# Will this change to a Trainium2 kernel pass its check?

The kernel runs 3 model parts in a row (falcon3, mt5d, qwen306) on the 8 cores of one Trainium2 chip. It is written with Tile and Bass and kept as a source tree under src/, which a build step joins into one file. The check builds it, runs it in the instruction-level simulator with the race detector on, and compares the outputs with a reference. The source before the change passes.

## The change

~~~diff
--- a/src/mt5d/cross.py
+++ b/src/mt5d/cross.py
@@ -1,6 +1,6 @@
 from src.common import norms, softmax
 from src.common.kernel import ACT, ALU, X, ds
-from src.mt5d import attention, memory, out
+from src.mt5d import attention, out
 from src.mt5d.config import DIM, GROUPS, HALVES, OWN, SCALE
 PARTS = (((0, 1), 0, 6), ((2, 3), 0, 6), ((4, 5), 0, 6), (tuple(range(6)), 6, 2))
 BANKS = (0, 1, 2, 7)
@@ -109,14 +109,11 @@
     read, factor = norms.power(k, p.small[:, R + 1:R + 2], k.bank[5][:, 0:1], DIM, sums(k, 1, k.bank[5], [late, factor]))
     k.P.wait(q_in, read, kept[2])
     ready.append(shifted(k, 2, reduced(k, 2, scores(k, 2)), factor))
-    values = memory.values(k, 6, 0, 4)
     own(k, kept)
     done = [exps(k, g, ready[g]) for g in range(3)]
     turn = lambda g: attention.turned(k, p.cp[g], p.cpT[g], [(g, 0, k.V, k.dve.tensor_copy)] + [(3 + g, 2, k.A, k.act.copy)] * (g == 2), done[g])
     weigh = lambda g: attention.weighed(k, g, p.cv, p.cpT[g], 640, turns[g])
-    turns = [turn(0)]
-    memory.take_values(k, 6, 0, 4, values, k.V, k.dve.tensor_copy)
-    turns.append(turn(1))
+    turns = [turn(0), turn(1)]
     k.P.wait(*p.cv_in)
     weighs = [weigh(0)]
     turns.append(turn(2))
--- a/src/mt5d/load.py
+++ b/src/mt5d/load.py
@@ -24,10 +24,9 @@
     for i, name in enumerate("qkv"):
         head_columns(k, name)
         beside(i)
+def cross_attention(k):
+    memory_columns(k, "ck")
+    memory_columns(k, "cv")
+    head_columns(k, "cq")
     plain(k, "wo", "w_o")
-def cross_attention(k):
-    memory(k)
-    memory_columns(k, "ck")
-    head_columns(k, "cq")
-    memory_columns(k, "cv")
 
--- a/src/schedule.py
+++ b/src/schedule.py
@@ -65,7 +65,9 @@
         down.first(k)
         down.product(k, (4, 5))
         m_load.self_attention(k, lambda i: load.down(k, 1, 4, ((0,), (1,), (2, 3))[i]))
-        load.down(k, 2, 4)
+        k.w.hold(p.bank_free[0], p.bank_free[1])
+        k.w.depth = 4
+        m_load.memory(k)
     down.send(k)
 def mt5d(k):
     p = k.m
@@ -84,16 +86,16 @@
         down.product(k, (9,))
     qkv.send_factors(k)
     with Section(k):
-        down.product(k, (7, 10))
+        memory.turn(k, range(5), (4, 5, 6, 7, 4))
     with Section(k):
         m_attention.run(k)
     mix = m_attention.send(k)
     with Section(k):
         qkv.gained(k, ("wcq",), "mt5d_g_c")
         cross.residual(k)
-        memory.turn(k, range(5), (3, 4, 5, 6, 3))
         memory.keys(k, (4, 5))
-        memory.take_values(k, 6, 4, 5, memory.values(k, 6, 4, 5), k.V, k.dve.tensor_copy)
+        memory.take_values(k, 6, 0, 4, memory.values(k, 6, 0, 4), k.A, k.act.copy)
+        memory.take_values(k, 3, 4, 5, memory.values(k, 3, 4, 5), k.V, k.dve.tensor_copy)
         reduce.copy(k)
         q_attention.zeros(k)
         q_qkv.gains(k)
@@ -107,44 +109,46 @@
         m_load.paired(k, "gate", "w_gate")
         m_load.paired(k, "up", "w_up")
         m_load.plain(k, "down", "w_down")
+        load.down(k, 2, 4)
         q_load.keys(k, 4, 8)
         k.w.hold(p.wo_free)
         q_load.front(k, "q")
         out.parts(k, "wco", (0, 1, 2, 5))
     out.send(k)
     with Section(k):
-        k.turner.run(k, 7, (4, 6, 7))
-        down.product(k, (11, 12))
+        k.turner.run(k, 6, (4, 6, 7))
+        down.product(k, (7, 10, 11))
     with Section(k):
         out.take(k, 5, p.x[:])
         p.norm.begin(p.x[:], "mt5d_g_m", p.x_in, p.h)
-        down.product(k, (13,), by_dve=True)
+        down.product(k, (12,), by_dve=True)
     qkv.send(k, p.h)
     with Section(k):
         k.w.hold(p.norm.factors(k.bank[6]))
         q_load.front(k, "kv")
         q_load.values(k, 0, 2)
         tables(k, GELU)
-        down.product(k, (14, 15))
+        down.product(k, (13, 14))
     qkv.send_factors(k)
     with Section(k):
-        k.turner.run(k, 6, (4, 5, 7))
-    with Section(k):
-        m_ffn.run(k)
+        k.turner.run(k, 7, (4, 5, 7))
+    with Section(k):
+        k.w.hold(m_ffn.run(k))
+        q_load.values(k, 2, 4)
     m_ffn.send_next(k)
     out.send(k)
 def qwen306(k):
     p = k.q
     with Section(k):
         tables(k, LN_EXP)
-        k.turner.run(k, 3, (4, 5, 6))
+        k.turner.run(k, 3, (0, 1, 2))
+        down.product(k, (15,))
     down.send_rest(k, 160, 368)
     with Section(k):
         q_qkv.take_x(k, 4)
         k.w.hold(p.x_arrived)
-        q_load.values(k, 2, 8)
+        q_load.values(k, 4, 8)
         q_load.rest(k)
-        q_load.plain(k, "down", "w_down")
         warm(k, 7, 4)
         q_qkv.run(k, 4, 5, 6, 3)
         warm(k, 7, 5)
@@ -155,6 +159,8 @@
         q_ffn.parts(k, p.wo, p.mix, 2, 2, p.part[0], p.mix_in, p.w_in["wo"])
     q_ffn.send(k, p.sum1, p.part[0])
     with Section(k):
+        k.w.hold_sent(p.part[0])
+        q_load.plain(k, "down", "w_down")
         reduce.rows(k, (5, 6), reduce.take(k, 1, y0))
         m_reduce.run(k, (3, 4))
     y0_in = reduce.send(k)
~~~

## Review

The diff moves down.product, memory.turn, memory.values and load calls between the Sections of src/schedule.py. What is the full order of Sections, loads, turner runs and products in that file before the change?

~~~text
$ cat -n src/schedule.py | sed -n '1,80p'
1	from src.common.consts import Consts
2	from src.common.exchange import Exchange
3	from src.common.kernel import Kernel
4	from src.common.lines import Section
5	from src.common.norms import Columns
6	from src.common.warm import warm
7	from src.falcon3 import attention, down, ffn, front, load, plan, reduce, wo
8	from src.mt5d import attention as m_attention, config as m_config, cross, ffn as m_ffn, load as m_load, memory, out, plan as m_plan, qkv, reduce as m_reduce
9	from src.qwen306 import attention as q_attention, cache, config as q_config, ffn as q_ffn, load as q_load, plan as q_plan, qkv as q_qkv
10	LN_EXP, SILU, GELU = "natural_log_exp_and_others", "silu_and_others", "gelu_apprx_tanh_and_others"
11	def tables(k, name):
12	    k.act.preload_act_table_set(name)
13	def falcon3(k):
14	    p = k.f
15	    with Section(k):
16	        tables(k, LN_EXP)
17	        k.w.depth = 6
18	        load.x(k)
19	        k.c.make(k)
20	        load.gain(k)
21	        load.turn_rows(k)
22	        k.c.load(k)
23	        k.rank = k.pool.partition_id()
24	        load.own_x(k)
25	        k.c.load_core(k)
26	        load.qkv(k)
27	        k.sp_rank = k.sp.partition_id()
28	        k.head = k.sp_rank % m_config.ACTIVE
29	        load.wo(k)
30	        load.gate_up(k, 0, "gate")
31	        k.c.make_rest(k)
32	        front.run(k)
33	    attention.send(k, 0)
34	    with Section(k):
35	        attention.second(k)
36	    attention.send(k, 1)
37	    with Section(k):
38	        k.c.turn_cols(k, k.bank[6])
39	        front.own_x(k)
40	        warm(k, 4, 11)
41	    for t in range(2):
42	        with Section(k):
43	            if t == 0:
44	                k.w.hold_sent(p.mix[1])
45	                load.gate_up(k, 0, "up", 0, 1)
46	            wo.run(k, t)
47	        wo.send(k, t)
48	    with Section(k):
49	        wo.squares(k)
50	        wo.residual(k)
51	        warm(k, 4, 14)
52	    wo.send_squares(k)
53	    wo.send_residual(k)
54	    with Section(k):
55	        k.w.hold_sent(p.x1g[1])
56	        k.w.depth = 4
57	        load.gate_up(k, 0, "up", 1, 2)
58	        load.gate_up(k, 1)
59	        ffn.start(k)
60	        for group in (2, 3):
61	            load.gate_up(k, group)
62	        load.down(k, 0, 4)
63	        k.w.depth = 6
64	        ffn.finish(k, lambda: tables(k, SILU))
65	        down.first(k)
66	        down.product(k, (4, 5))
67	        m_load.self_attention(k, lambda i: load.down(k, 1, 4, ((0,), (1,), (2, 3))[i]))
68	        load.down(k, 2, 4)
69	    down.send(k)
70	def mt5d(k):
71	    p = k.m
72	    with Section(k):
73	        qkv.gained(k, ("wq", "wk", "wv"), "mt5d_g_a")
74	        down.others(k, 6)
75	        down.product(k, (6,))
76	    with Section(k):
77	        tables(k, LN_EXP)
78	        p.norm.square(p.y0[:], reduce.add_up(k, 4))
79	        down.product(k, (8,), by_dve=True)
80	    qkv.send(k, p.y0)
~~~

Lines 1 to 80 gave the falcon3 order; load.down(k, 2, 4) ends its last Section at line 68. What follows from line 80, and which Sections hold the products (7, 10) to (14, 15) and the turner runs?

~~~text
$ cat -n src/schedule.py | sed -n '80,159p'
80	    qkv.send(k, p.y0)
81	    with Section(k):
82	        k.w.hold(p.norm.factors(k.bank[5]))
83	        m_load.cross_attention(k)
84	        down.product(k, (9,))
85	    qkv.send_factors(k)
86	    with Section(k):
87	        down.product(k, (7, 10))
88	    with Section(k):
89	        m_attention.run(k)
90	    mix = m_attention.send(k)
91	    with Section(k):
92	        qkv.gained(k, ("wcq",), "mt5d_g_c")
93	        cross.residual(k)
94	        memory.turn(k, range(5), (3, 4, 5, 6, 3))
95	        memory.keys(k, (4, 5))
96	        memory.take_values(k, 6, 4, 5, memory.values(k, 6, 4, 5), k.V, k.dve.tensor_copy)
97	        reduce.copy(k)
98	        q_attention.zeros(k)
99	        q_qkv.gains(k)
100	    k.x.arrive(mix, block=True)
101	    down.send_rest(k, 0, 160)
102	    with Section(k):
103	        cross.run(k)
104	        k.w.hold(p.mix_arrived)
105	        m_load.head_rows(k, "co")
106	        q_load.keys(k, 0, 4)
107	        m_load.paired(k, "gate", "w_gate")
108	        m_load.paired(k, "up", "w_up")
109	        m_load.plain(k, "down", "w_down")
110	        q_load.keys(k, 4, 8)
111	        k.w.hold(p.wo_free)
112	        q_load.front(k, "q")
113	        out.parts(k, "wco", (0, 1, 2, 5))
114	    out.send(k)
115	    with Section(k):
116	        k.turner.run(k, 7, (4, 6, 7))
117	        down.product(k, (11, 12))
118	    with Section(k):
119	        out.take(k, 5, p.x[:])
120	        p.norm.begin(p.x[:], "mt5d_g_m", p.x_in, p.h)
121	        down.product(k, (13,), by_dve=True)
122	    qkv.send(k, p.h)
123	    with Section(k):
124	        k.w.hold(p.norm.factors(k.bank[6]))
125	        q_load.front(k, "kv")
126	        q_load.values(k, 0, 2)
127	        tables(k, GELU)
128	        down.product(k, (14, 15))
129	    qkv.send_factors(k)
130	    with Section(k):
131	        k.turner.run(k, 6, (4, 5, 7))
132	    with Section(k):
133	        m_ffn.run(k)
134	    m_ffn.send_next(k)
135	    out.send(k)
136	def qwen306(k):
137	    p = k.q
138	    with Section(k):
139	        tables(k, LN_EXP)
140	        k.turner.run(k, 3, (4, 5, 6))
141	    down.send_rest(k, 160, 368)
142	    with Section(k):
143	        q_qkv.take_x(k, 4)
144	        k.w.hold(p.x_arrived)
145	        q_load.values(k, 2, 8)
146	        q_load.rest(k)
147	        q_load.plain(k, "down", "w_down")
148	        warm(k, 7, 4)
149	        q_qkv.run(k, 4, 5, 6, 3)
150	        warm(k, 7, 5)
151	        q_attention.scores(k, 4, 5, 6)
152	        y0 = reduce.sums(k, 1)
153	        q_attention.turned(k, 4, 5, 6)
154	        q_attention.mixed(k, 4)
155	        q_ffn.parts(k, p.wo, p.mix, 2, 2, p.part[0], p.mix_in, p.w_in["wo"])
156	    q_ffn.send(k, p.sum1, p.part[0])
157	    with Section(k):
158	        reduce.rows(k, (5, 6), reduce.take(k, 1, y0))
159	        m_reduce.run(k, (3, 4))
~~~

The diff calls down.product with new chunk groups in src/schedule.py, whose import at line 7 names src/falcon3/down.py. Which banks and weights does product use, and what does each chunk number mean?

~~~text
$ cat -n src/falcon3/down.py | sed -n '1,80p'
1	from src.common.tokens import pairs
2	from src.falcon3.config import DOWN, MT5
3	def move(k, i, b, full, by_dve=False):
4	    p = k.f
5	    line, copy = (k.V, k.dve.tensor_copy) if i % 2 or by_dve else (k.A, k.act.copy)
6	    line.wait(full)
7	    for at, n in ((0, 24), (24, 8)) if i >= MT5 else ((0, 24),):
8	        src = b[:, 8 * at:8 * at + 8 * n].rearrange("p (s n) -> p s n", s=8)
9	        last = copy(p.part[1][:, :, 32 * (i - MT5) + at:32 * (i - MT5) + at + n] if i >= MT5 else p.part[0][:, :, 24 * i:24 * i + 24], src)
10	    p.bank_free[i % 4] = line.up(last)
11	def matmul(k, i, j):
12	    p, n = k.f, 256 if i >= MT5 else 192
13	    part = next(g for g in range(3) if i < DOWN[g + 1])
14	    k.P.wait(p.hid_in[j], p.down_in[part][j])
15	    return k.pe.matmul(k.bank[i % 4][:, 0:n], p.down[part][:, j, pairs(i - DOWN[part])], p.hid[:, j, 0:n], start=j == 0, stop=j == 7)
16	def others(k, bank):
17	    p, b = k.f, k.bank[bank]
18	    for i in range(MT5):
19	        for j in range(8):
20	            mm = k.pe.matmul(b[:, 64 * i:64 * i + 64], p.down[0][:, j, pairs(i)], p.hid[:, j, 192:256], start=i == 0 and j == 0, stop=j == 7,
21	                             skip_group_check=True)
22	    k.A.wait(k.P.up(mm))
23	    out = p.part[1][:, :, 320:368].rearrange("p s (i n) -> p s i n", i=MT5)
24	    k.A.up(k.act.copy(out, b[:, 0:384].rearrange("p (i s n) -> p s i n", i=MT5, s=8)))
25	def first(k):
26	    p = k.f
27	    k.P.wait(*(p.bank_free[i] for i in range(4)))
28	    for j in range(8):
29	        for i in range(4):
30	            mm = matmul(k, i, j)
31	            if j == 7:
32	                move(k, i, k.bank[i], k.P.up(mm))
33	def product(k, tiles, by_dve=False):
34	    p = k.f
35	    for i in tiles:
36	        k.P.wait(p.bank_free[i % 4])
37	        for j in range(8):
38	            mm = matmul(k, i, j)
39	        move(k, i, k.bank[i % 4], k.P.up(mm), by_dve)
40	def send(k):
41	    k.x.scatter(k.f.part_in[0][:], k.f.part[0][:], "R p S f -> S p R f")
42	def send_rest(k, lo, hi):
43	    k.x.scatter(k.f.part_in[1][:, :, lo:hi], k.f.part[1][:, :, lo:hi], "R p S f -> S p R f")
~~~

src/falcon3/down.py lines 3 to 24 and 42 to 43 gave the writes of p.part[1] by tile and the sends by column range. What are MT5 and DOWN, how is part[1] placed, and which lines read or hold it?

~~~text
$ grep -rnE 'MT5\b|DOWN\b|\bpart_in\b|part\[1\]|\.part = |send_rest|hold_sent|def scatter|def arrive|part_sent|memory\.(turn|values|take_values)|p\.down\b' src
src/schedule.py:44:                k.w.hold_sent(p.mix[1])
src/schedule.py:55:        k.w.hold_sent(p.x1g[1])
src/schedule.py:94:        memory.turn(k, range(5), (3, 4, 5, 6, 3))
src/schedule.py:96:        memory.take_values(k, 6, 4, 5, memory.values(k, 6, 4, 5), k.V, k.dve.tensor_copy)
src/schedule.py:101:    down.send_rest(k, 0, 160)
src/schedule.py:141:    down.send_rest(k, 160, 368)
src/schedule.py:171:        q_ffn.parts(k, p.down, p.hid, 3, 2, p.part[1], hid, p.w_in["down"])
src/schedule.py:173:    sum2_in = k.x.to_first(p.sum2[:], lambda r: p.sum2[:, r, :], p.part[1][:])
src/schedule.py:190:    into = (*f.mix_all, *f.x1_all, f.ssq_all, f.x1_own, *f.part_in, m.h_all, m.r_all, m.mix_all, m.part_in, m.next_in, q.sum1, q.sum2)
src/qwen306/plan.py:41:        self.part = [E.take(f"q_part{i}", [128, 128], BF16, live) for i in range(2)]
src/common/stages.py:1:F_FRONT, F_ATT, F_WO, F_WO2, F_FFN, F_FFN2, F_DOWN, F_DOWN2 = range(8)
src/common/stream.py:21:    def hold_sent(self, tensor):
src/common/exchange.py:22:    def arrive(self, arrival, block=False):
src/common/exchange.py:27:    def scatter(self, dst, src, pattern):
src/mt5d/reduce.py:7:    k.V.wait(added(k, b[:, 0:144], lambda s: p.part_in[:, s, :]))
src/mt5d/cross.py:112:    values = memory.values(k, 6, 0, 4)
src/mt5d/cross.py:118:    memory.take_values(k, 6, 0, 4, values, k.V, k.dve.tensor_copy)
src/mt5d/plan.py:2:from src.common.stages import F_DOWN, F_DOWN2, F_FFN, F_FFN2, F_FRONT, M_CO, M_CROSS, M_FFN, M_MID, M_OUT, M_QKV, M_SELF, Q_ATT, Q_QKV
src/mt5d/plan.py:8:        self.mem = A.take("m_mem", [128, 5, 768], BF16, (F_DOWN, M_CROSS))
src/mt5d/plan.py:9:        self.memT = A.take("m_memT", [128, 6, 640], BF16, (F_DOWN, M_CROSS))
src/mt5d/plan.py:28:        self.part_in = B.take("m_part_in", [128, 8, 144], BF16, (M_SELF, Q_ATT))
src/mt5d/plan.py:30:        self.part = B.take("m_part", [128, 8, 6, 24], BF16, (M_SELF, Q_ATT))
src/mt5d/ffn.py:30:            mm = k.pe.matmul(o[:, 16 * i:16 * i + 16], p.down[:, j, pairs(i)], p.l_hid[:, j, :], start=i == 0 and j == 0, stop=j == 1,
src/mt5d/ffn.py:44:                mm = k.pe.matmul(b[:, 192 * (i % 2):192 * (i % 2) + 192], p.down[:, j, pairs(i)], p.hid[:, j, :],
src/mt5d/out.py:29:    k.x.scatter(k.m.part_in[:], k.m.part[:].rearrange("p s i n -> p s (i n)"), "R p S f -> S p R f")
src/mt5d/out.py:32:    k.V.wait(added(k, k.bank[bank][:, 0:144], lambda s: p.part_in[:, s, :]))
src/falcon3/down.py:2:from src.falcon3.config import DOWN, MT5
src/falcon3/down.py:7:    for at, n in ((0, 24), (24, 8)) if i >= MT5 else ((0, 24),):
src/falcon3/down.py:9:        last = copy(p.part[1][:, :, 32 * (i - MT5) + at:32 * (i - MT5) + at + n] if i >= MT5 else p.part[0][:, :, 24 * i:24 * i + 24], src)
src/falcon3/down.py:12:    p, n = k.f, 256 if i >= MT5 else 192
src/falcon3/down.py:13:    part = next(g for g in range(3) if i < DOWN[g + 1])
src/falcon3/down.py:15:    return k.pe.matmul(k.bank[i % 4][:, 0:n], p.down[part][:, j, pairs(i - DOWN[part])], p.hid[:, j, 0:n], start=j == 0, stop=j == 7)
src/falcon3/down.py:18:    for i in range(MT5):
src/falcon3/down.py:20:            mm = k.pe.matmul(b[:, 64 * i:64 * i + 64], p.down[0][:, j, pairs(i)], p.hid[:, j, 192:256], start=i == 0 and j == 0, stop=j == 7,
src/falcon3/down.py:23:    out = p.part[1][:, :, 320:368].rearrange("p s (i n) -> p s i n", i=MT5)
src/falcon3/down.py:24:    k.A.up(k.act.copy(out, b[:, 0:384].rearrange("p (i s n) -> p s i n", i=MT5, s=8)))
src/falcon3/down.py:41:    k.x.scatter(k.f.part_in[0][:], k.f.part[0][:], "R p S f -> S p R f")
src/falcon3/down.py:42:def send_rest(k, lo, hi):
src/falcon3/down.py:43:    k.x.scatter(k.f.part_in[1][:, :, lo:hi], k.f.part[1][:, :, lo:hi], "R p S f -> S p R f")
src/falcon3/reduce.py:3:from src.falcon3.config import MT5, OUT
(58 lines in all)
~~~

The two sends of part[1] in src/falcon3/down.py lines 42 to 43 go through k.x, and src/schedule.py line 2 imports Exchange from src/common/exchange. What does scatter wait for before it reads its source, and what does arrive do?

~~~text
$ cat -n src/common/exchange.py | sed -n '1,80p'
1	from concourse import mybir
2	from concourse.libnrt import ArmIdentity, get_dma_mask_from_physical
3	ARMS = 128
4	def core_of(arm, rank):
5	    first = int(arm) - int(arm) % 8
6	    chip = [ArmIdentity(first + q, n=ARMS) for q in range(8)]
7	    return next(a.pa for a in chip if a.logical % 8 == rank)
8	def route(arm, source, target):
9	    return get_dma_mask_from_physical(core_of(arm, source).phys, core_of(arm, target).phys)
10	class Exchange:
11	    def __init__(self, k, sems, shared):
12	        self.tc = k.tc
13	        self.block = k.tc.collective(replica_groups=[list(range(8))], sems=sems, shared_outs=shared)
14	        self.cc = self.block.__enter__()
15	        self.free = list(self.cc.sems)
16	    def send(self, dst, src, late, **pattern):
17	        sem = self.free.pop(0)
18	        arrival = sem, self.cc.remote_dma_broadcast_einops(dst, src, remote_sem=sem, **pattern), dst
19	        if late:
20	            return arrival
21	        self.arrive(arrival)
22	    def arrive(self, arrival, block=False):
23	        sem, inc, dst = arrival
24	        self.cc.wait_inc(sem, inc, acquire=[dst], block_collective=block)
25	    def gather(self, dst, src, pattern, late=False):
26	        return self.send(dst, src, late, repeat=pattern)
27	    def scatter(self, dst, src, pattern):
28	        self.send(dst, src, False, rearrange=pattern)
29	    def to_first(self, dst, slot, src):
30	        sem = self.free.pop(0)
31	        for arm in self.tc.SwitchCoreId([mybir.EngineType.Pool], n=ARMS):
32	            rank, target = arm.logical % 8, core_of(arm, 0)
33	            self.cc.remote_dma(slot(rank), src, remote_sem=sem, pid=target.pnc, routing_id=target.rid,
34	                               dma_engine_mask=route(arm, rank, 0))
35	        return sem, dst
36	    def first_has(self, *arrivals):
37	        for arm in self.tc.SwitchCoreId([mybir.EngineType.Pool], n=ARMS):
38	            if arm.logical % 8 == 0:
39	                for sem, dst in arrivals:
40	                    self.cc.wait_inc(sem, sum(route(arm, r, 0).bit_count() for r in range(8)), acquire=[dst])
41	    def close(self):
42	        self.block.__exit__(None, None, None)
~~~

The Sections of the diff come from src/common/lines, imported at src/schedule.py line 4. How does a Section order its instructions against the scatter outside it, and what do up and wait set?

~~~text
$ cat -n src/common/lines.py | sed -n '1,80p'
1	class Counter:
2	    def __init__(self, k, name):
3	        self.k, self.sem, self.n, self.base, self.clocks = k, k.tc.alloc_semaphore(name), 0, 0, {}
4	        k.counters.append(self)
5	    def up(self, ins, by=1, line=None):
6	        ins.then_inc(self.sem, by)
7	        self.n += by
8	        self.clocks[self.n] = dict(line.seen)
9	        return self, self.n
10	def implies(mark, other):
11	    (who, n), (c, m) = mark, other
12	    return n >= m if who is c else who.clocks[n].get(c, 0) >= m
13	class Line(Counter):
14	    def __init__(self, k, eng, name):
15	        super().__init__(k, name)
16	        self.eng, self.seen, self.name, self.open = eng, {}, name, set()
17	    def up(self, ins):
18	        mark = super().up(ins, 1, self)
19	        for touched in self.open:
20	            self.k.section.touch(mark, *touched)
21	        self.open = set()
22	        return mark
23	    def wait(self, *marks):
24	        for m in marks:
25	            if m is None:
26	                continue
27	            who, n = m
28	            if n > who.base and n > self.seen.get(who, 0):
29	                self.eng.wait_ge(who.sem, n - who.base)
30	                for c, v in (*who.clocks[n].items(), (who, n)):
31	                    self.seen[c] = max(v, self.seen.get(c, 0))
32	class Engine:
33	    def __init__(self, line):
34	        self.line = line
35	    def __getattr__(self, name):
36	        method, line = getattr(self.line.eng, name), self.line
37	        def call(*args, **kw):
38	            named = (("out" if i == 0 else "", a) for i, a in enumerate(args))
39	            for key, a in (*named, *kw.items()):
40	                if hasattr(a, "tensor"):
41	                    line.open.add((a.tensor.name, key in ("out", "accum_out")))
42	            return method(*args, **kw)
43	        return call
44	class Section:
45	    def __init__(self, k):
46	        self.k, self.done, self.last = k, {}, {}
47	    def __enter__(self):
48	        for c in self.k.counters:
49	            c.base = c.n
50	        self.body = self.k.tc.tile_critical(done=self.done)
51	        self.body.__enter__()
52	        self.k.section = self
53	        return self
54	    def touch(self, mark, name, writes):
55	        who, n = mark
56	        self.last.setdefault((name, writes), {})[who] = n
57	    def marks(self, name):
58	        found = dict(self.last.get((name, True), {}))
59	        if not (found and name in self.k.arena.constants):
60	            for who, n in self.last.get((name, False), {}).items():
61	                found[who] = max(n, found.get(who, 0))
62	        found = list(found.items())
63	        return [m for m in found if not any(implies(o, m) for o in found if o is not m)]
64	    def __exit__(self, *exc):
65	        if exc[0] is None:
66	            for c in self.k.counters:
67	                if c.n > c.base:
68	                    self.done[c.sem, c.n - c.base] = []
69	                assert not getattr(c, "open", None), f"{c.name}: no mark behind the uses of {c.open}"
70	            for name in dict.fromkeys(name for name, _ in self.last):
71	                for who, n in self.marks(name):
72	                    self.done.setdefault((who.sem, n - who.base), []).append(self.k.arena.tensors[name][:])
73	        self.k.section = None
74	        return self.body.__exit__(*exc)
~~~

The move in src/falcon3/down.py line 9 writes p.part[1] of k.f, whose plan module src/schedule.py line 7 imports. Where is part placed and what else lies in the same bytes?

~~~text
$ cat -n src/falcon3/plan.py | sed -n '1,70p'
1	from src.common.arena import BF16, F32
2	from src.falcon3.config import DOWN
3	from src.common.stages import F_ATT, F_DOWN, F_FFN, F_FFN2, F_FRONT, F_WO, F_WO2, M_CO, M_FFN, M_MID, M_OUT, M_QKV, M_SELF, Q_FFN, Q_OUT
4	EARLY = (F_FRONT, F_FRONT)
5	class Plan:
6	    def __init__(self, a):
7	        self.ffn_in = {}
8	        A = a.region("A")
9	        self.x_rows = A.take("f_x_rows", [128, 2, 2048], BF16, EARLY)
10	        self.xT = A.take("f_xT", [128, 16, 256], BF16, EARLY)
11	        self.wq, self.wk, self.wv = (A.take(f"f_w{n}", [128, 16, 256], BF16, EARLY) for n in "qkv")
12	        self.wo = A.take("f_wo", [128, 16, 256], BF16, (F_FRONT, F_WO2))
13	        B = a.region("B0"), a.region("B1")
14	        self.gate, self.up = ([r.take(f"f_{n}{g}", [128, 4, 1024], BF16, (F_FRONT, F_FFN)) for g in range(4)] for r, n in zip(B, ("gate", "up")))
15	        C = a.region("C")
16	        self.down_in = [[], [], []]
17	        self.down = [C.take(f"f_down{i}", [128, 8, 128 * (DOWN[i + 1] - DOWN[i])], BF16, (F_FFN, M_CO)) for i in range(3)]
18	        self.x_gained = a.region("C").take("f_x_gained", [128, 2, 256], F32, (F_FRONT, F_WO2))
19	        E = a.region("E")
20	        self.mix_all = [E.take(f"f_mix_all{t}", [128, 8, 256], BF16, (F_ATT, F_WO2)) for t in range(2)]
21	        self.x1_all = [E.take(f"f_x1_all{t}", [128, 8, 256], BF16, (F_WO, F_FFN2)) for t in range(2)]
22	        self.x1_own = E.take("f_x1_own", [128, 8, 64], BF16, (F_WO2, Q_FFN))
23	        self.ssq_all = E.take("f_ssq_all", [8, 256], F32, (F_WO, F_FFN))
24	        self.part_in = [a.region(r, at).take(f"f_part_in{i}", [128, 8, n], BF16, live) for i, (r, at, n, live) in enumerate((
25	            ("E", 0, 144, (F_DOWN, M_QKV)), ("A", 40, 368, (M_CO, Q_FFN))))]
26	        self.part = [a.region("E", 8 + 2.25 * i).take(f"f_part{i}", [128, 8, n], BF16, (F_DOWN, last)) for i, (n, last) in enumerate((
27	            (144, M_SELF), (368, Q_FFN)))]
28	        self.junk = a.region("E", 8).take("f_junk", [128, 2048], BF16, EARLY)
29	        S = a.region("S", 0, 8)
30	        self.q, self.k, self.v = (S.take(f"f_{n}", [128, 2, 256], BF16, (F_FRONT, F_ATT)) for n in "qkv")
31	        self.mix = [S.take(f"f_mix{t}", [128, 256], BF16, (F_ATT, F_WO2)) for t in range(2)]
32	        self.x_ownT = S.take("f_x_ownT", [128, 2, 256], BF16, (F_FRONT, F_WO2))
33	        self.rbc = S.take("f_rbc", [128, 256], F32, (F_FRONT, F_FFN2))
34	        self.small = S.take("f_small", [128, 16], F32, (F_FRONT, F_FFN))
35	        F = a.region("S", 8, 9)
36	        self.t1, self.t2 = (F.take(f"f_t{i}", [128, 2, 256], F32, EARLY) for i in (1, 2))
37	        self.tables = F.take("f_tables", [128, 2, 256], F32, EARLY)
38	        self.cos_rows, self.sin_rows = (F.take(f"f_{n}_rows", [128, 2, 128], BF16, EARLY) for n in ("cos", "sin"))
39	        self.diag = F.take("f_diag", [128, 2, 128], F32, EARLY)
40	        self.gain, self.gain_raw = F.take("f_gain", [128, 16], F32, EARLY), F.take("f_gain_raw", [128, 16], BF16, EARLY)
41	        W = a.region("S", 8, 8)
42	        self.x1f = [W.take(f"f_x1f{t}", [128, 2, 128], F32, (F_WO, F_FFN)) for t in range(2)]
43	        self.x1g = [W.take(f"f_x1g{t}", [128, 256], BF16, (F_WO, F_FFN)) for t in range(2)]
44	        self.sq = [W.take(f"f_sq{t}", [128, 256], BF16, (F_WO, F_WO2)) for t in range(2)]
45	        self.x1b = W.take("f_x1b", [128, 8, 64], BF16, (F_WO, F_FFN))
46	        self.ssq = W.take("f_ssq", [1, 256], F32, (F_WO, F_FFN))
47	        self.diag2 = W.take("f_diag2", [128, 2, 128], F32, (F_WO, F_FFN))
48	        T = a.region("S", 17, 4)
49	        self.p = [T.take(f"f_p{t}", [128, 256], BF16, (F_ATT, F_ATT)) for t in range(2)]
50	        self.pT = [T.take(f"f_pT{t}", [128, 2, 128], BF16, (F_ATT, F_ATT)) for t in range(2)]
51	        self.plain = a.region("S", 20).take("f_plain", [128, 2, 256], BF16, EARLY)
52	        self.x_own = a.region("S", 19).take("f_x_own", [128, 2, 256], BF16, (F_FRONT, F_ATT))
53	        self.hid = a.region("S", 0).take("f_hid", [128, 8, 256], BF16, (F_FFN, M_CO))
54	        self.act = [a.region("S", 4 + 3 * t).take(f"f_act{t}", [128, 256], F32, (F_FFN, F_FFN2)) for t in range(2)]
55	        self.glu = [a.region("S", 16 + 2 * t).take(f"f_glu{t}", [128, 2, 256], F32, (F_FFN, F_FFN2)) for t in range(2)]
56	        Y = a.region("S", 8, 5)
57	        self.y0T = Y.take("f_y0T", [128, 16, 32], BF16, (F_DOWN, Q_OUT))
58	        self.y0r = Y.take("f_y0r", [32, 2048], BF16, (M_OUT, Q_OUT))
~~~

src/falcon3/plan.py lines 20 to 27 put part[1] in region E at 8 + 2.25 and part_in[1] in region A at 40; the numbers MT5 and DOWN were not among the printed lines. What are MT5 and DOWN, asked from src/falcon3/down.py lines 9 and 13?

~~~text
$ grep -rnE '^.*(MT5|DOWN|OUT)\b.*=|bank_free|down_in|part_in\[1\]' src/falcon3
src/falcon3/down.py:9:        last = copy(p.part[1][:, :, 32 * (i - MT5) + at:32 * (i - MT5) + at + n] if i >= MT5 else p.part[0][:, :, 24 * i:24 * i + 24], src)
src/falcon3/down.py:10:    p.bank_free[i % 4] = line.up(last)
src/falcon3/down.py:14:    k.P.wait(p.hid_in[j], p.down_in[part][j])
src/falcon3/down.py:15:    return k.pe.matmul(k.bank[i % 4][:, 0:n], p.down[part][:, j, pairs(i - DOWN[part])], p.hid[:, j, 0:n], start=j == 0, stop=j == 7)
src/falcon3/down.py:24:    k.A.up(k.act.copy(out, b[:, 0:384].rearrange("p (i s n) -> p s i n", i=MT5, s=8)))
src/falcon3/down.py:27:    k.P.wait(*(p.bank_free[i] for i in range(4)))
src/falcon3/down.py:36:        k.P.wait(p.bank_free[i % 4])
src/falcon3/down.py:43:    k.x.scatter(k.f.part_in[1][:, :, lo:hi], k.f.part[1][:, :, lo:hi], "R p S f -> S p R f")
src/falcon3/reduce.py:12:    added(k, b[:, 0:320], lambda s: p.part_in[1][:, s, 0:320], x1(k)[:, MT5:OUT, :])
src/falcon3/reduce.py:13:    return added(k, b[:, 320:368], lambda s: p.part_in[1][:, s, 320:368], x1(k)[:, 0:MT5, 24:32], first=False)
src/falcon3/reduce.py:17:    k.dve.tensor_copy(p.y0T[:, MT5:OUT, :], b[:, 0:320].rearrange("p (i n) -> p i n", n=32))
src/falcon3/reduce.py:18:    return k.V.up(k.dve.tensor_copy(p.y0T[:, 0:MT5, 24:32], b[:, 320:368].rearrange("p (i n) -> p i n", n=8)))
src/falcon3/config.py:4:OUT = 16
src/falcon3/config.py:5:MT5 = 6
src/falcon3/config.py:6:DOWN = (0, 6, 12, 16)
src/falcon3/plan.py:16:        self.down_in = [[], [], []]
src/falcon3/ffn.py:31:    p.bank_free[m] = scaled
src/falcon3/ffn.py:48:    p.hid_in, p.bank_free, p.rows = [], {}, []
src/falcon3/load.py:49:        p.down_in[part] += n * [k.w.load(p.down[part], p.down[part][:, j:j + n, :], src[:, j:j + n, :])]
~~~

src/falcon3/config.py lines 5 and 6 give MT5 = 6 and DOWN = (0, 6, 12, 16), so tiles 7 and 10 write columns 32 to 64 and 128 to 160 of part[1]. From a.region and the live stages of src/falcon3/plan.py: when are tiles created and released, and what did those columns hold before?

~~~text
$ cat -n src/common/arena.py | sed -n '1,80p'
1	from concourse import mybir
2	KIB = 1024
3	REGIONS = {"K": 7, "A": 48, "B0": 32, "B1": 32, "C": 32, "D": 15, "E": 18, "S": 21, "X": 2.5}
4	F32, BF16 = mybir.dt.float32, mybir.dt.bfloat16
5	SIZE = {F32: 4, BF16: 2}
6	def row_bytes(shape, dtype):
7	    size = SIZE[dtype]
8	    for n in shape[1:]:
9	        size *= n
10	    return size
11	class Arena:
12	    def __init__(self, nc):
13	        self.nc, self.total = nc, int(sum(REGIONS.values()) * KIB)
14	        self.base = -(-nc._sbuf_addr_for_side(None) // 32) * 32
15	        self.slab = nc.alloc_sbuf_tensor("slab", [128, self.total], mybir.dt.uint8)
16	        self.taken, self.constants = [], set()
17	        self.bank = [nc.alloc_psum_tensor(f"bank{i}", [128, 512], F32) for i in range(8)]
18	        self.tensors = {b.name: b for b in self.bank}
19	    def place(self, name, shape, dtype, at, live):
20	        end = at + row_bytes(shape, dtype)
21	        assert at % 32 == 0 and end <= self.total, (name, at, end)
22	        for other, lo, hi, span in self.taken:
23	            apart = at >= hi or end <= lo or live[0] > span[1] or span[0] > live[1]
24	            assert apart, f"{name} {at}..{end} {live} meets {other} {lo}..{hi} {span}"
25	        self.taken.append((name, at, end, live))
26	        t = self.nc.alloc_sbuf_tensor_at(name, list(shape), dtype, offset=self.base + at)
27	        self.tensors[t.name] = t
28	        return t
29	    def region(self, name, at=0.0, size=None):
30	        names = list(REGIONS)
31	        start = int(sum(REGIONS[n] for n in names[:names.index(name)]) * KIB)
32	        end = start + int(REGIONS[name] * KIB)
33	        at = start + int(at * KIB)
34	        return Region(self, at, end if size is None else at + int(size * KIB))
35	class Region:
36	    def __init__(self, arena, at, end):
37	        self.arena, self.at, self.end = arena, at, end
38	    def take(self, name, shape, dtype, live):
39	        t = self.arena.place(name, shape, dtype, self.at, live)
40	        self.at += -(-row_bytes(shape, dtype) // 32) * 32
41	        assert self.at <= self.end, f"{name}: region over by {self.at - self.end}"
42	        return t
~~~

src/common/arena.py lines 19 to 27 allocate fixed addresses with declared live spans and no clearing, so columns not written by tiles 7 and 10 keep older bytes. hold_sent was pointed to at src/common/stream.py line 21: does anything there order a later write of part[1] after the remote send has read it?

~~~text
$ cat -n src/common/stream.py | sed -n '1,60p'
1	from src.common.lines import Counter
2	DEPTH = 6
3	class Stream:
4	    def __init__(self, k):
5	        self.k, self.line = k, k.S
6	        self.slots = [Counter(k, f"w{i}") for i in range(DEPTH)]
7	        self.depth, self.marks, self.held = 4, [], []
8	    def load(self, tensor, dst, src):
9	        slot = self.slots[len(self.marks) % DEPTH]
10	        self.line.wait((slot, slot.n))
11	        if len(self.marks) >= self.depth:
12	            self.line.wait(self.marks[-self.depth])
13	        mark = slot.up(self.line.eng.dma_start(out=dst, in_=src), 16, self.line)
14	        self.marks.append(mark)
15	        for touched in ((tensor.name, True), *self.held):
16	            self.k.section.touch(mark, *touched)
17	        self.held = []
18	        return mark
19	    def hold(self, *marks):
20	        self.line.wait(*marks)
21	    def hold_sent(self, tensor):
22	        sp = self.line.eng
23	        sp.clobber_nop([sp.lower_ap(tensor[:])])
24	        self.held.append((tensor.name, True))
25	class Batch:
26	    def __init__(self, k, name, line):
27	        self.k, self.count, self.tensors, self.line = k, Counter(k, name), set(), line
28	    def load(self, tensor, dst, src):
29	        self.count.up(self.line.eng.dma_start(out=dst, in_=src), 16, self.line)
30	        self.tensors.add(tensor.name)
31	    def close(self):
32	        mark = (self.count, self.count.n)
33	        for name in self.tensors:
34	            self.k.section.touch(mark, name, True)
35	        return mark
~~~

src/common/stream.py lines 21 to 24 clobber a sent tensor only on explicit request, and no such request names part[1]. Which file under lib/concourse decides whether a read of bytes that hold another tensor's data, or a write that overlaps a DMA read, is reported?

~~~text
$ grep -rnE '[Uu]ninit|[Ss]tale|never written|race_detect|RaceDetect|data race|overwritten' lib/concourse
(library or docs, not printed)
~~~

The grep pointed to lib/concourse/race_detector.pyi, class RaceDetector from line 112. The copies of tiles 7 and 10 now come after the send of src/schedule.py line 101 has read their columns: which kinds of error does that detector name, and is a read of bytes never written through the named tensor among them?

~~~text
$ cat -n lib/concourse/race_detector.pyi | sed -n '1,80p'
(library or docs, not printed)
~~~

The printed part of lib/concourse/race_detector.pyi, which ended at line 80, names race, bank-conflict and hang classes; it did not show how a read of bytes never written through the named tensor is classed. Open: whether such a read or the later write is reported first, and the spans of memory.turn and the qwen306 loads. Does the changed kernel fail as a bad read?

## Verdict

1. The change drops product(7, 10) from src/schedule.py line 87 and places product(7, 10, 11) after out.send, while the send of columns 0 to 160 stays at line 101.
2. MT5 = 6 (src/falcon3/config.py line 5) and move writes at 32 * (i - MT5) (src/falcon3/down.py line 9). Tile 7 writes columns 32 to 64 and tile 10 writes columns 128 to 160 of part[1].
3. Before, both tiles were copied before line 101. Now their copies follow it, and scatter (src/common/exchange.py lines 27 and 28) reads both ranges while they are unwritten. Region E is placed at fixed addresses without clearing (src/common/arena.py lines 19 to 27). The second send, line 141, covers columns 160 to 368, so neither range is sent again. src/falcon3/reduce.py line 12 adds columns 0 to 320 of part_in[1]. This hazard fires.
4. The late copies also write part[1] after that send has read it. No hold_sent for part[1] was printed in the old tree. A data race there is open, but it comes later than the read.
5. Tile 11 (columns 160 to 192) and tile 15 (288 to 320) are still copied before line 141, which closes the second send.
6. Still open: the new places of memory.turn, memory.values and the weight loads, including their stream order and PSUM banks. A build refusal there was not excluded.
7. The unwritten read weighs most. The likely result is a bad read; wrong values would follow if no tracker caught it.

Forecast: bad read.

## The check

~~~text
tile_stack_falcon3_mt5d_qwen306.py: 41 modules, 1879 lines
E   concourse.bass_interp.WorkerFailure: Worker process crashed during simulation: 4 (exit code 1), 6 (exit code 1), 7 (exit code 1)
E   Worker 4 raised RuntimeError: Attempt to read data for sbuf tensor timed_kernel/f_part1_135 (id: 48) accessed memory that's potentially conflicting with
E     - timed_kernel/f_x1_all0_128 (debug: Some(OpDebugInfo(OpDebugInfoData { op_name: None, tensorizer_id: None, filename: Some("tile_stack_falcon3_mt5d_qwen306.py"), lineno: Some(29), bass_funcname: Some("common_arena__Arena.place"), kernel_name: Some("test_tile_stack_falcon3_mt5d_qwen306:timed_kernel"), 
E    [len(self.mem_ids) = 200]
E   caused by RuntimeError: in instruction I-2020: OpDebugInfo(OpDebugInfoData { op_name: None, tensorizer_id: None, filename: Some("tile_stack_falcon3_mt5d_qwen306.py"), lineno: Some(308), bass_funcname: Some("common_exchange__Exchange.send"), kernel_name: Some("test_tile_stack_falcon3_mt5d_qwen306:timed_kernel"), 
E   (The other workers' errors are in this exception's `raised`, and on stderr.)
1 failed
~~~

## Finding the cause

The run read f_part1 bytes last written through f_x1_all0, as tiles 7 and 10 are copied after the send. A later send would move the arrival at f_part_in1, placed at A 40. Which mt5d tensors of region A reach those bytes, and until which stage?

~~~text
$ cat -n src/mt5d/plan.py | sed -n '1,60p'
1	from src.common.arena import BF16, F32
2	from src.common.stages import F_DOWN, F_DOWN2, F_FFN, F_FFN2, F_FRONT, M_CO, M_CROSS, M_FFN, M_MID, M_OUT, M_QKV, M_SELF, Q_ATT, Q_QKV
3	from src.mt5d.config import KEYS
4	class Plan:
5	    def __init__(self, a):
6	        self.w_in = {}
7	        A = a.region("A", 24, 15)
8	        self.mem = A.take("m_mem", [128, 5, 768], BF16, (F_DOWN, M_CROSS))
9	        self.memT = A.take("m_memT", [128, 6, 640], BF16, (F_DOWN, M_CROSS))
10	        A = a.region("A")
11	        self.wo = A.take("m_wo", [128, 6, 768], BF16, (F_FFN, M_CROSS))
12	        self.xs = A.take("m_xs", [128, 6, 192], F32, (M_MID, M_CROSS))
13	        self.xsq = a.region("A", 45.75).take("m_xsq", [128, 6, 192], BF16, (M_MID, M_CROSS))
14	        self.xh = a.region("E", 8).take("m_xh", [128, 6, 192], BF16, (M_MID, M_CROSS))
15	        D = a.region("D")
16	        for n in ("wck", "wcv", "wq", "wk", "wv", "wcq"):
17	            setattr(self, n, D.take("m_" + n, [128, 6, 128], BF16, (F_FRONT, M_CROSS)))
18	        self.wco = D.take("m_wco", [128, 768], BF16, (F_FRONT, M_CO))
19	        self.ck = D.take("m_ck", [128, 640], BF16, (F_FRONT, M_CROSS))
20	        self.cv = D.take("m_cv", [128, 5, 128], BF16, (F_FRONT, M_CROSS))
21	        B = a.region("B0")
22	        self.gate = B.take("m_gate", [128, 6, 256], BF16, (F_FFN2, M_FFN))
23	        self.up = B.take("m_up", [128, 6, 256], BF16, (F_FFN2, M_FFN))
24	        self.down = B.take("m_down", [128, 2, 768], BF16, (F_FFN2, M_FFN))
25	        self.h_all = B.take("m_h_all", [128, 8, 144], BF16, (M_QKV, M_FFN))
26	        self.r_all = B.take("m_r_all", [128, 8, 24], F32, (M_QKV, M_FFN))
27	        self.mix_all = B.take("m_mix_all", [128, 8, 192], BF16, (M_SELF, M_CROSS))
28	        self.part_in = B.take("m_part_in", [128, 8, 144], BF16, (M_SELF, Q_ATT))
29	        self.next_in = B.take("m_next_in", [128, 8, 96], BF16, (M_FFN, Q_QKV))
30	        self.part = B.take("m_part", [128, 8, 6, 24], BF16, (M_SELF, Q_ATT))
31	        self.next = B.take("m_next", [128, 6, 16], BF16, (M_FFN, Q_ATT))
32	        self.hid = B.take("m_hid", [128, 2, 192], BF16, (M_FFN, M_FFN))
33	        self.l_g, self.l_act = B.take("m_l_g", [128, 64], F32, (M_FFN, M_FFN)), B.take("m_l_act", [128, 32], F32, (M_FFN, M_FFN))
34	        self.l_hid = B.take("m_l_hid", [128, 2, 16], BF16, (M_FFN, M_FFN))
35	        self.g = [B.take(f"m_g{i}", [128, 2, 192], F32, (M_FFN, M_FFN)) for i in range(2)]
36	        self.act = [B.take(f"m_act{i}", [128, 192], F32, (M_FFN, M_FFN)) for i in range(2)]
37	        self.y1T = B.take("m_y1T", [128, 6, 24], BF16, (M_OUT, Q_ATT))
38	        self.y1r = B.take("m_y1r", [24, 768], BF16, (M_OUT, Q_ATT))
39	        S = a.region("S", 4, 4)
40	        live = (F_DOWN2, Q_ATT)
41	        self.y0 = S.take("m_y0", [128, 6, 24], BF16, live)
42	        self.x = S.take("m_x", [128, 6, 24], F32, live)
43	        self.h = S.take("m_h", [128, 6, 24], BF16, live)
44	        self.sq = S.take("m_sq", [128, 6, 24], BF16, live)
45	        self.r = S.take("m_r", [128, 24], F32, live)
46	        self.small = S.take("m_small", [128, 16], F32, live)
47	        self.qk = S.take("m_qk", [128, 2, 192], BF16, live)
48	        self.mix = S.take("m_mix", [128, 192], BF16, live)
49	        self.inv = S.take("m_inv", [128, 192], F32, live)
50	        self.memT_in, self.cv_in = [], []
51	        S = a.region("S", 13, 8)
52	        self.vT = S.take("m_vT", [128, 192], BF16, (M_QKV, M_SELF))
53	        self.v = S.take("m_v", [128, 2, 128], BF16, (M_QKV, M_SELF))
54	        self.p = [S.take(f"m_p{g}", [128, n], BF16, (M_SELF, M_SELF)) for g, n in enumerate(KEYS)]
55	        self.pT = [S.take(f"m_pT{g}", [128, -(-n // 128), 128], BF16, (M_SELF, M_SELF)) for g, n in enumerate(KEYS)]
56	        S = a.region("S", 13, 8)
57	        self.cp = [S.take(f"m_cp{g}", [128, 640], BF16, (M_CROSS, M_CROSS)) for g in range(3)]
58	        self.cpT = [S.take(f"m_cpT{g}", [128, 5, 128], BF16, (M_CROSS, M_CROSS)) for g in range(3)]
~~~

The printed order of src/schedule.py is from before the change. How do the sends, products and turner runs stand in the changed file around the send of columns 0 to 160?

~~~text
$ cat -n src/schedule.py | sed -n '80,159p'
80	        p.norm.square(p.y0[:], reduce.add_up(k, 4))
81	        down.product(k, (8,), by_dve=True)
82	    qkv.send(k, p.y0)
83	    with Section(k):
84	        k.w.hold(p.norm.factors(k.bank[5]))
85	        m_load.cross_attention(k)
86	        down.product(k, (9,))
87	    qkv.send_factors(k)
88	    with Section(k):
89	        memory.turn(k, range(5), (4, 5, 6, 7, 4))
90	    with Section(k):
91	        m_attention.run(k)
92	    mix = m_attention.send(k)
93	    with Section(k):
94	        qkv.gained(k, ("wcq",), "mt5d_g_c")
95	        cross.residual(k)
96	        memory.keys(k, (4, 5))
97	        memory.take_values(k, 6, 0, 4, memory.values(k, 6, 0, 4), k.A, k.act.copy)
98	        memory.take_values(k, 3, 4, 5, memory.values(k, 3, 4, 5), k.V, k.dve.tensor_copy)
99	        reduce.copy(k)
100	        q_attention.zeros(k)
101	        q_qkv.gains(k)
102	    k.x.arrive(mix, block=True)
103	    down.send_rest(k, 0, 160)
104	    with Section(k):
105	        cross.run(k)
106	        k.w.hold(p.mix_arrived)
107	        m_load.head_rows(k, "co")
108	        q_load.keys(k, 0, 4)
109	        m_load.paired(k, "gate", "w_gate")
110	        m_load.paired(k, "up", "w_up")
111	        m_load.plain(k, "down", "w_down")
112	        load.down(k, 2, 4)
113	        q_load.keys(k, 4, 8)
114	        k.w.hold(p.wo_free)
115	        q_load.front(k, "q")
116	        out.parts(k, "wco", (0, 1, 2, 5))
117	    out.send(k)
118	    with Section(k):
119	        k.turner.run(k, 6, (4, 6, 7))
120	        down.product(k, (7, 10, 11))
121	    with Section(k):
122	        out.take(k, 5, p.x[:])
123	        p.norm.begin(p.x[:], "mt5d_g_m", p.x_in, p.h)
124	        down.product(k, (12,), by_dve=True)
125	    qkv.send(k, p.h)
126	    with Section(k):
127	        k.w.hold(p.norm.factors(k.bank[6]))
128	        q_load.front(k, "kv")
129	        q_load.values(k, 0, 2)
130	        tables(k, GELU)
131	        down.product(k, (13, 14))
132	    qkv.send_factors(k)
133	    with Section(k):
134	        k.turner.run(k, 7, (4, 5, 7))
135	    with Section(k):
136	        k.w.hold(m_ffn.run(k))
137	        q_load.values(k, 2, 4)
138	    m_ffn.send_next(k)
139	    out.send(k)
140	def qwen306(k):
141	    p = k.q
142	    with Section(k):
143	        tables(k, LN_EXP)
144	        k.turner.run(k, 3, (0, 1, 2))
145	        down.product(k, (15,))
146	    down.send_rest(k, 160, 368)
147	    with Section(k):
148	        q_qkv.take_x(k, 4)
149	        k.w.hold(p.x_arrived)
150	        q_load.values(k, 4, 8)
151	        q_load.rest(k)
152	        warm(k, 7, 4)
153	        q_qkv.run(k, 4, 5, 6, 3)
154	        warm(k, 7, 5)
155	        q_attention.scores(k, 4, 5, 6)
156	        y0 = reduce.sums(k, 1)
157	        q_attention.turned(k, 4, 5, 6)
158	        q_attention.mixed(k, 4)
159	        q_ffn.parts(k, p.wo, p.mix, 2, 2, p.part[0], p.mix_in, p.w_in["wo"])
~~~

Printed: every m_ tensor of region A in src/mt5d/plan.py is live to M_CROSS at most, while f_part_in1 starts at M_CO, so a later arrival there meets none of them. The send stands at src/schedule.py line 103, the products at line 120. Does the check pass with the send behind line 120?

The message names a read of f_part1 in Exchange.send that finds bytes of f_x1_all0. src/schedule.py line 103 sends columns 0 to 160 of part[1]. Tile 7 fills columns 32 * (7 - 6) = 32 to 64 and tile 10 fills 32 * (10 - 6) = 128 to 160 (src/falcon3/down.py line 9, MT5 = 6). The change replaced product(7, 10), which stood before that send, by memory.turn at line 89, and put both tiles in product(7, 10, 11) at line 120, behind the send. Region E keeps the older x1 bytes at those addresses, so the send reads them. The send must follow line 120; line 102, arrive(mix, block=True), stays ahead of it.

~~~diff
--- a/src/schedule.py
+++ b/src/schedule.py
@@ -100,7 +100,6 @@
         q_attention.zeros(k)
         q_qkv.gains(k)
     k.x.arrive(mix, block=True)
-    down.send_rest(k, 0, 160)
     with Section(k):
         cross.run(k)
         k.w.hold(p.mix_arrived)
@@ -118,6 +117,7 @@
     with Section(k):
         k.turner.run(k, 6, (4, 6, 7))
         down.product(k, (7, 10, 11))
+    down.send_rest(k, 0, 160)
     with Section(k):
         out.take(k, 5, p.x[:])
         p.norm.begin(p.x[:], "mt5d_g_m", p.x_in, p.h)
~~~

The read error on f_part1 will be gone, since tiles 6 to 10 are all copied before the send. The kernel will likely pass; the remaining risk is another hazard of the moved weight loads or banks, which those lines did not close.

~~~text
tile_stack_falcon3_mt5d_qwen306.py: 41 modules, 1879 lines
Relative error of output 0 in the simulator: 4.505e-03
Relative error of output 1 in the simulator: 7.315e-03
Relative error of output 2 in the simulator: 7.254e-03
1 passed
~~~

The fix was run again with one part left out at a time (lines of the changed kernel):
- src/schedule.py:103: needed; without it: E   IndexError: pop from empty list
- src/schedule.py:121: needed; without it: E   concourse.bass_interp.WorkerFailure: Worker process crashed during simulation: 4 (exit code 1)

## Why

The change moved the products of tiles 7 and 10 from before down.send_rest(k, 0, 160) in src/schedule.py to after it. By src/falcon3/down.py line 9 with MT5 = 6, these tiles fill columns 32 to 64 and 128 to 160 of f_part1, inside the sent range. The failing run stopped in Exchange.send: its read of f_part1 met memory potentially conflicting with f_x1_all0. With only the send moved behind product(7, 10, 11), the kernel passed. The run without line 121 lacks this send altogether, so its crash does not isolate the order.

In these runs, the send of columns 0 to 160 failed ahead of the products of tiles 7 and 10, and the kernel passed in both versions where the products of tiles 6 to 10 stood ahead of it.

Read before the verdict: src/schedule.py:1-80, src/schedule.py:80-159, src/falcon3/down.py:1-80, src/common/exchange.py:1-80, src/common/lines.py:1-80, src/falcon3/plan.py:1-70, src/common/arena.py:1-80, src/common/stream.py:1-60, lib/concourse/race_detector.pyi:1-80.
